# Will this change to a Trainium2 kernel pass its check?

The kernel runs 3 model parts in a row (wan, longf, mobilellm) on the 8 cores of one Trainium2 chip. It is written with Tile and Bass and kept as a source tree under src/, which a build step joins into one file. The check builds it, runs it in the instruction-level simulator with the race detector on, and compares the outputs with a reference. The source before the change passes.

## The change

~~~diff
--- a/src/common/attend.py
+++ b/src/common/attend.py
@@ -7,7 +7,7 @@
 def columns_of(k):
     return k.shape[1] if len(k.shape) == 2 else k.shape[1] * k.shape[2]
 class Attend:
-    def __init__(self, kit, s, units, wide, out_bank, heat=(), refill=(0, None), banks=(0, 1, 2), step=None):
+    def __init__(self, kit, s, units, wide, out_bank, heat=(), refill=(None, None), banks=(0, 1, 2), step=None):
         self.banks, self.step = banks, step or (lambda n, place: None)
         self.back = 2 if wide else len(banks)
         self.refill = refill
--- a/src/longf/attend.py
+++ b/src/longf/attend.py
@@ -28,7 +28,7 @@
             kit.nc.scalar.preload_act_table_set(EXP_SET)
             parts = Parts(kit, s)
             parts.begin()
-            pipe = Attend(kit, s, [unit(kit, s, parts, n) for n in range(2 * C.TILES)], False, lambda n: 5 + n // 2 % 2, banks=(0, 1), step=parts.step)
+            pipe = Attend(kit, s, [unit(kit, s, parts, n) for n in range(2 * C.TILES)], False, lambda n: 5 + n // 2 % 2, [(7, 0)] * 6 + [(7, 1)] * 7, banks=(0, 1), step=parts.step)
             pipe.run()
             parts.finish()
             pipe.finish(sb["l_q"], sb["l_k"], sb["l_v"], sb["upper"], sb["lower"])
--- a/src/longf/project.py
+++ b/src/longf/project.py
@@ -49,9 +49,11 @@
         self.values(1, 7)
         self.s.pe.after(*self.free[2])
     def step(self, n, place):
-        if place != "last" or n > 4:
+        if place != "last" or n > 5:
             return
-        if n < 2:
+        if n == 5:
+            self.s.pe.after(*self.free[7])
+        elif n < 2:
             bank = (2, 7)[n]
             self.s.pe.after(*self.free[bank])
             self.features(("l_k", "l_q")[n], 1, bank)
--- a/src/mobilellm/attend.py
+++ b/src/mobilellm/attend.py
@@ -33,7 +33,7 @@
         with section(kit, "mobilellm attention") as s:
             tiles = Tiles(kit, s)
             tiles.begin()
-            pipe = Attend(kit, s, [unit(kit, s, tiles, n) for n in range(12)], False, lambda n: place(n)[2], [(2, 2)] * 3 + [(2, 1)] * 12, (0, "m_send0"), (0, 1), tiles.step)
+            pipe = Attend(kit, s, [unit(kit, s, tiles, n) for n in range(12)], False, lambda n: place(n)[2], [(2, 2)] * 3 + [(2, 1)] * 12, banks=(0, 1), step=tiles.step)
             pipe.run()
             tiles.finish()
             pipe.finish(sb["m_qk"], sb["m_raw"], sb["lower"])
--- a/src/mobilellm/project.py
+++ b/src/mobilellm/project.py
@@ -68,6 +68,7 @@
         for i in range(4):
             self.copy(i)
         self.residual()
+        self.s.refill(upto="m_send0")
         self.sums(0)
         self.columns()
         for i in range(1, 4):
@@ -87,8 +88,6 @@
             self.add(n // 2 + 1)
         if n in (0, 2, 4) and place == "last":
             self.turn(n // 2 + 1)
-        if n == 6 and place == "last":
-            self.s.sp.after(self.s.pe)
     def finish(self):
         s, sb, ps = self.s, self.kit.sb, self.kit.ps
         s.finish(s.dve, sb["m_rstd"], sb["m_ra"], sb["m_rb"], sb["m_rot"], sb["m_cos2"], sb["m_sin2"], sb["m_yt"], sb["m_xt"], sb["m_raw"])
~~~

## Review

The change touches Attend's heat and refill arguments, a free[7] wait in longf, and a refill call in mobilellm. What does src/common/attend.py do with heat and refill?

~~~text
$ cat -n src/common/attend.py | sed -n '1,80p'
1	from src.common.base import ACT, ALU, AX
2	from src.common.warm import warm
3	class Unit:
4	    def __init__(self, q, keys, values, out, store, masks=(), ready=None):
5	        self.q, self.keys, self.values, self.out, self.store, self.masks, self.ready = q, keys, values, out, store, masks, ready
6	        self.width = 128 * len(values)
7	def columns_of(k):
8	    return k.shape[1] if len(k.shape) == 2 else k.shape[1] * k.shape[2]
9	class Attend:
10	    def __init__(self, kit, s, units, wide, out_bank, heat=(), refill=(0, None), banks=(0, 1, 2), step=None):
11	        self.banks, self.step = banks, step or (lambda n, place: None)
12	        self.back = 2 if wide else len(banks)
13	        self.refill = refill
14	        self.kit, self.s, self.units, self.wide, self.out_bank, self.heat = kit, s, units, wide, out_bank, heat
15	        self.probs, self.turns = (kit.sb[name + "_wide" * wide] for name in ("prob", "prob_t"))
16	        self.scored, self.topped, self.exped, self.ready, self.turned, self.emptied, self.mixed = ({} for _ in range(7))
17	        self.freed = {}
18	    def scores_at(self, n):
19	        return self.kit.pair(n % 2) if self.wide else self.kit.bank(self.banks[n % self.back])
20	    def turned_at(self, n):
21	        return self.kit.pair(2) if self.wide else self.kit.bank(3 + n % 2)
22	    def scores(self, n):
23	        pe, u = self.s.pe, self.units[n]
24	        if u.ready:
25	            pe.after(*u.ready())
26	        if n >= self.back:
27	            pe.after(self.s.act, self.exped[n - self.back])
28	        p, at = self.scores_at(n), 0
29	        for k in u.keys:
30	            width = columns_of(k)
31	            masks = [(b, m) for b, m in u.masks if at <= 128 * b < at + width]
32	            last = pe.engine.matmul(p[:, at:at + width], lhsT=u.q, rhs=k, start=True, stop=not masks)
33	            for j, (b, m) in enumerate(masks):
34	                last = pe.engine.matmul(p[:, 128 * b:128 * b + 128], lhsT=self.kit.sb["ident"][:], rhs=self.kit.sb[m][:], start=False, stop=j == len(masks) - 1)
35	            at += width
36	        self.scored[n] = pe.did(last)
37	    def column(self, n, j):
38	        return self.kit.sb["att_stat"][:, 4 * (n % 4) + j:4 * (n % 4) + j + 1]
39	    def top(self, n):
40	        dve, u = self.s.dve, self.units[n]
41	        dve.after(self.s.pe, self.scored[n])
42	        if n >= 4:
43	            dve.after(self.s.act, self.exped[n - 4])
44	        self.topped[n] = dve.did(dve.engine.tensor_reduce(out=self.column(n, 0), in_=self.scores_at(n)[:, 0:u.width], axis=AX.X, op=ALU.max, negate=True))
45	    def exp(self, n):
46	        act, u = self.s.act, self.units[n]
47	        act.after(self.s.dve, self.topped[n])
48	        if n >= 3:
49	            act.after(self.s.pe, self.turned[n - 3])
50	        if n >= 4:
51	            act.after(self.s.dve, self.ready[n - 4])
52	        self.exped[n] = act.did(act.engine.activation(self.prob(n), self.scores_at(n)[:, 0:u.width], ACT.Exp, bias=self.column(n, 0), accum_out=self.column(n, 1)))
53	    def prob(self, n):
54	        return self.probs[:, n % 3, 0:self.units[n].width]
55	    def diagonal(self, n):
56	        dve = self.s.dve
57	        dve.after(self.s.act, self.exped[n])
58	        if n >= 3:
59	            dve.after(self.s.pe, self.turned[n - 3])
60	        dve.did(dve.engine.reciprocal(out=self.column(n, 2), in_=self.column(n, 1)))
61	        dve.after(dve)
62	        diag = self.kit.sb["diag"][:, n % 3, :]
63	        self.ready[n] = dve.did(dve.engine.tensor_scalar(out=diag, in0=self.kit.sb["ident"][:], scalar1=self.column(n, 2), scalar2=None, op0=ALU.mult))
64	    def turn(self, n):
65	        pe, act, dve, u = self.s.pe, self.s.act, self.s.dve, self.units[n]
66	        pe.after(dve, self.ready[n])
67	        back = 1 if self.wide else 2
68	        if n >= back:
69	            for line, count in self.emptied[n - back]:
70	                pe.after(line, count)
71	        t, prob, ends = self.turned_at(n), self.prob(n), {}
72	        for b in range(u.width // 128):
73	            last = pe.engine.matmul(t[:, b * 128:(b + 1) * 128], lhsT=prob[:, b * 128:(b + 1) * 128], rhs=self.kit.sb["diag"][:, n % 3, :], start=True, stop=True)
74	            if b == 3:
75	                ends[512] = pe.did(last)
76	        ends[u.width] = self.turned[n] = ends.get(u.width) or pe.did(last)
77	        out = self.turns[:, n % 3, 0:u.width]
78	        split = [(act, 0, 512), (dve, 512, 1024)] if self.wide and n % 3 == 1 else [(act, 0, u.width)]
79	        self.emptied[n] = []
80	        for line, lo, hi in split:
~~~

Lines 1-80 of src/common/attend.py store heat and refill but do not yet use them; the default refill changes from (0, None) to (None, None). Where are both used in the rest of the file?

~~~text
$ cat -n src/common/attend.py | sed -n '80,150p'
80	        for line, lo, hi in split:
81	            if n >= 3:
82	                line.after(pe, self.mixed[n - 3])
83	            line.after(pe, ends[hi])
84	            copy = line.engine.activation(out[:, lo:hi], t[:, lo:hi], ACT.Copy) if line is act else line.engine.tensor_copy(out[:, lo:hi], t[:, lo:hi])
85	            self.emptied[n].append((line, line.did(copy)))
86	    def mix(self, n):
87	        pe, u = self.s.pe, self.units[n]
88	        bank = self.out_bank(n)
89	        if bank in self.freed:
90	            pe.after(self.s.dve, self.freed[bank])
91	        for line, count in self.emptied[n]:
92	            pe.after(line, count)
93	        blocks = len(u.values)
94	        for b, v in enumerate(u.values):
95	            rhs = self.turns[:, n % 3, b * 128:(b + 1) * 128]
96	            last = pe.engine.matmul(u.out, lhsT=v, rhs=rhs, start=b == 0, stop=b == blocks - 1)
97	        self.mixed[n] = pe.did(last)
98	        if u.store:
99	            self.s.dve.after(pe, self.mixed[n])
100	            self.freed[bank] = u.store(self.s.dve)
101	    def run(self):
102	        last = len(self.units) - 1
103	        for n in range(last + 4):
104	            for m in ([n] if self.back == 2 else [0, 1] if n == 0 else [n + 1]):
105	                if m <= last:
106	                    self.scores(m)
107	            if n == self.refill[0]:
108	                self.s.refill(self.s.pe, self.scored[n], self.refill[1])
109	            if n < len(self.heat):
110	                warm(self.kit, self.s, *self.heat[n])
111	            if 0 <= n - 1 <= last:
112	                self.exp(n - 1)
113	            if 0 <= n - 2 <= last:
114	                self.diagonal(n - 2)
115	            if n <= last:
116	                self.top(n)
117	            self.step(n, "middle")
118	            if 0 <= n - 2 <= last:
119	                self.turn(n - 2)
120	            if 0 <= n - 3 <= last:
121	                self.mix(n - 3)
122	            self.step(n, "last")
123	    def finish(self, *read):
124	        kit, s = self.kit, self.s
125	        s.finish(s.dve, kit.sb["att_stat"], kit.sb["diag"], *kit.ps, kit.sb["ident"], self.turns)
126	        s.finish(s.act, self.probs, self.turns, *kit.ps)
127	        s.finish(s.pe, self.probs, kit.sb["ident"], self.turns, *[kit.sb["heat"]] * bool(self.heat), *read)
~~~

Which lines of src/ define or call refill, and which of them take an upto or a load name such as m_send0?

~~~text
$ grep -rnE 'refill|m_send0|upto' src
src/wan/norm.py:78:        s.refill(dve, ready, "w_o5")
src/wan/output.py:12:        s.refill(pe, ends[0])
src/wan/up.py:36:                s.refill(pe, n)
src/mobilellm/up.py:23:        s.refill(*ready[C.BLOCKS])
src/mobilellm/attend.py:36:            pipe = Attend(kit, s, [unit(kit, s, tiles, n) for n in range(12)], False, lambda n: place(n)[2], [(2, 2)] * 3 + [(2, 1)] * 12, (0, "m_send0"), (0, 1), tiles.step)
src/common/lines.py:38:            self.refill()
src/common/lines.py:39:    def refill(self, line=None, n=None, upto=None):
src/common/lines.py:43:        while (slot := stream.free(upto)) is not None:
src/common/stream.py:46:    def free(self, upto):
src/common/stream.py:47:        ready = self.issued < min(self.at[upto] if upto else len(self.loads), self.released + RING_SLOTS)
src/common/attend.py:10:    def __init__(self, kit, s, units, wide, out_bank, heat=(), refill=(0, None), banks=(0, 1, 2), step=None):
src/common/attend.py:13:        self.refill = refill
src/common/attend.py:107:            if n == self.refill[0]:
src/common/attend.py:108:                self.s.refill(self.s.pe, self.scored[n], self.refill[1])
src/longf/output.py:22:        s.refill(upto="m_up2")
src/longf/project.py:44:        self.s.refill(self.s.pe)
src/longf/up.py:23:                s.refill(upto="m_up2")
~~~

The longf part is still open. What does step in src/longf/project.py do for each n, and which banks does free cover?

~~~text
$ cat -n src/longf/project.py | sed -n '1,80p'
1	from src.common.base import ACT
2	from src.longf import config as C
3	PARTS = ((0, 384), (384, 640))
4	def pieces(x, f, lo, hi):
5	    if lo == 0:
6	        yield 0, 128, x[:, :, f, C.MAIN:C.OWN]
7	        lo = 128
8	    yield lo, hi - lo, x[:, (lo - 128) // C.MAIN:(hi - 128) // C.MAIN, f, 0:C.MAIN]
9	class Parts:
10	    def __init__(self, kit, s):
11	        self.kit, self.s, self.w = kit, s, s.weights("l_qkv")
12	        self.emptied, self.copied, self.free = {}, {}, {}
13	    def copy(self, i):
14	        kit, dve = self.kit, self.s.dve
15	        src = C.slots(kit.sb["l_x"][:], i)
16	        out = kit.sb["l_xt"][:, :, 128 * i:128 * i + 128].rearrange("p f (r u) -> p r f u", r=src.shape[1])
17	        self.copied[i] = dve.did(kit.nc.vector.tensor_copy(out, src))
18	    def features(self, name, part, bank):
19	        kit, pe, act, a = self.kit, self.s.pe, self.s.act, int(name == "l_q")
20	        (lo, hi), p = PARTS[part], kit.bank(bank)
21	        for f in range(C.KT):
22	            for at, n, x in pieces(kit.sb["l_x"], f, lo, hi):
23	                last = kit.nc.tensor.matmul(p[:, at - lo:at - lo + n], lhsT=self.w[:, f, 1 - a, :], rhs=x, start=f == 0 and at == lo, stop=f == C.KT - 1, skip_group_check=True)
24	        act.after(pe, pe.did(last))
25	        bias = kit.sb["l_bq"][:] if a else kit.sb["l_vecs"][:, 1:2]
26	        out = kit.sb[name][:, lo:hi]
27	        n = act.did(kit.nc.scalar.activation(out, p[:, 0:hi - lo], ACT.Identity, scale=C.SCALE if a else 1.0, bias=bias))
28	        self.emptied[name, part] = self.free[bank] = (act, n)
29	    def values(self, i, bank):
30	        kit, pe, dve = self.kit, self.s.pe, self.s.dve
31	        p = kit.bank(bank)[:, 0:128]
32	        if bank in self.free:
33	            pe.after(*self.free[bank])
34	        pe.after(dve, self.copied[i])
35	        kit.nc.tensor.matmul(p, lhsT=kit.sb["ones_sq"][64:65, :], rhs=kit.sb["l_brow"][64:65, 0:128], start=True, stop=False)
36	        for f in range(C.KT):
37	            last = kit.nc.tensor.matmul(p, lhsT=kit.sb["l_xt"][:, f, 128 * i:128 * i + 128], rhs=self.w[:, f, 2, :], start=False, stop=f == C.KT - 1)
38	        dve.after(pe, pe.did(last))
39	        self.free[bank] = self.valued = (dve, dve.did(kit.nc.vector.tensor_copy(kit.sb["l_v"][:, i, :], p)))
40	    def begin(self):
41	        for i in range(2):
42	            self.copy(i)
43	        self.features("l_k", 0, 0)
44	        self.s.refill(self.s.pe)
45	        self.features("l_q", 0, 1)
46	        for i in range(2, C.TILES):
47	            self.copy(i)
48	        self.values(0, 2)
49	        self.values(1, 7)
50	        self.s.pe.after(*self.free[2])
51	    def step(self, n, place):
52	        if place != "last" or n > 4:
53	            return
54	        if n < 2:
55	            bank = (2, 7)[n]
56	            self.s.pe.after(*self.free[bank])
57	            self.features(("l_k", "l_q")[n], 1, bank)
58	        else:
59	            self.values(n, (2, 7, 2)[n - 2])
60	    def finish(self):
61	        s, sb = self.s, self.kit.sb
62	        s.keep("l_qkv")
63	        s.finish(s.dve, sb["l_v"], sb["l_xt"])
64	        s.finish(s.pe, sb["l_x"], sb["l_xt"], sb["ones_sq"], sb["l_brow"])
65	        s.finish(s.act, sb["l_k"], sb["l_q"], sb["l_vecs"], sb["l_bq"])
~~~

The mobilellm part is still open. What stands around residual, sums and step in src/mobilellm/project.py?

~~~text
$ cat -n src/mobilellm/project.py | sed -n '1,80p'
1	from src.common.base import ACT, ALU, EXP_SET, ds
2	from src.common.warm import warm
3	SUMS = (2, 5, 6, 4)
4	class Tiles:
5	    def __init__(self, kit, s):
6	        self.kit, self.s = kit, s
7	        self.copied, self.summed, self.emptied, self.added, self.turned, self.stored = ({} for _ in range(6))
8	    def copy(self, i):
9	        kit, line = self.kit, self.s.act if i >= 2 else self.s.dve
10	        dst = kit.sb["m_xt"][:, :, 128 * i:128 * i + 128].rearrange("p f (r u) -> p r f u", r=2)
11	        src = kit.sb["m_yt"][:, 2 * i:2 * i + 2, :, :]
12	        self.copied[i] = (line, line.did(kit.nc.scalar.activation(dst, src, ACT.Copy) if line is self.s.act else kit.nc.vector.tensor_copy(dst, src)))
13	    def sums(self, i):
14	        kit, pe = self.kit, self.s.pe
15	        pe.after(*self.copied[i])
16	        for k in range(6):
17	            last = kit.nc.tensor.matmul(kit.bank(SUMS[i])[:, 0:320], lhsT=kit.sb["m_xt"][:, k, 128 * i:128 * i + 128], rhs=kit.sb["m_wqkv"][:, k, :], start=k == 0, stop=k == 5)
18	        self.summed[i] = pe.did(last)
19	    def columns(self):
20	        kit, pe, dve = self.kit, self.s.pe, self.s.dve
21	        row, p = kit.sb["m_r_all"][:].rearrange("p r u -> p (r u)"), kit.bank(3)[:, 0:4]
22	        for i in range(4):
23	            last = kit.nc.tensor.matmul(p[:, i:i + 1], lhsT=row[0:1, 128 * i:128 * i + 128], rhs=kit.sb["ident_f"][0:1, 0:1], start=True, stop=True)
24	        dve.after(pe, pe.did(last))
25	        self.s.act.after(dve, dve.did(kit.nc.vector.tensor_copy(kit.sb["m_rstd"][:], p)))
26	    def empty(self, i):
27	        kit, act = self.kit, self.s.act
28	        act.after(self.s.pe, self.summed[i])
29	        self.emptied[i] = act.did(kit.nc.scalar.activation(kit.sb["m_raw"][:, i, :], kit.bank(SUMS[i])[:, 0:320], ACT.Copy, scale=kit.sb["m_rstd"][:, i:i + 1]))
30	    def rotate(self, i):
31	        nc, sb, dve = self.kit.nc, self.kit.sb, self.s.dve
32	        heads = lambda x: x.rearrange("p (h e) -> p h e", h=4)
33	        x, a, b = heads(sb["m_raw"][:, i, 0:256]), heads(sb["m_ra"][:, i % 2, :]), heads(sb["m_rb"][:, i % 2, :])
34	        dve.after(self.s.act, self.emptied[i])
35	        dve.did(nc.vector.tensor_tensor(out=a, in0=x, in1=sb["m_cos2"][:, i, :].unsqueeze(1).to_broadcast([128, 4, 64]), op=ALU.mult))
36	        for half in range(2):
37	            to, frm = slice(32 * half, 32 * half + 32), slice(32 - 32 * half, 64 - 32 * half)
38	            sin = sb["m_sin2"][:, i, to].unsqueeze(1).to_broadcast([128, 4, 32])
39	            dve.did(nc.vector.tensor_tensor(out=b[:, :, to], in0=x[:, :, frm], in1=sin, op=ALU.mult))
40	    def add(self, i):
41	        nc, sb, dve = self.kit.nc, self.kit.sb, self.s.dve
42	        a, b = (sb[name][:, i % 2, :].rearrange("p (h e) -> p h e", h=4) for name in ("m_ra", "m_rb"))
43	        rot, twice = sb["m_rot"][:, i, :, :], lambda v: v[:, 3:4, :].to_broadcast([128, 2, 64])
44	        dve.after(dve)
45	        dve.did(nc.vector.tensor_tensor(out=rot[:, 0:2, :], in0=a[:, 0:2, :], in1=b[:, 0:2, :], op=ALU.add))
46	        dve.did(nc.vector.tensor_tensor(out=rot[:, 2:4, :], in0=twice(a), in1=twice(b), op=ALU.add))
47	        self.added[i] = dve.did(nc.vector.tensor_tensor(out=rot[:, 4:6, :], in0=a[:, 2:4, :], in1=b[:, 2:4, :], op=ALU.add))
48	    def turn(self, i):
49	        kit, pe, act = self.kit, self.s.pe, self.s.act
50	        pe.after(self.s.dve, self.added[i])
51	        if i:
52	            pe.after(act, self.stored[i - 1])
53	        p, flat = kit.bank16(7)[:, 0:384], kit.sb["m_rot"][:, i, :, :].rearrange("p h e -> p (h e)")
54	        for j in range(3):
55	            last = kit.nc.tensor.transpose(p[:, 128 * j:128 * j + 128], flat[:, 128 * j:128 * j + 128], kit.sb["ident"][:])
56	        act.after(pe, pe.did(last))
57	        self.stored[i] = act.did(kit.nc.scalar.activation(kit.sb["m_qk"][:, i, :, :], p.rearrange("p (a b) -> p a b", a=3), ACT.Copy))
58	    def residual(self):
59	        s, sb, pid = self.s, self.kit.sb, self.kit.pid_sp
60	        half = pid % 2
61	        for i in (1, 3):
62	            s.sp.after(*self.copied[i])
63	        parts = [(sb["m_yo"][:, lo:hi, :], sb["m_xt"][:, ds(at, hi - lo), ds(pid // 2 * 128, 128)]) for lo, hi, at in ((0, 2, half * 4), (2, 5, half * -2 + 2))]
64	        s.load("load_j", sb["m_yo"], parts, reads=[sb["m_xt"]])
65	    def begin(self):
66	        self.kit.nc.scalar.preload_act_table_set(EXP_SET)
67	        warm(self.kit, self.s, 5, 17)
68	        for i in range(4):
69	            self.copy(i)
70	        self.residual()
71	        self.sums(0)
72	        self.columns()
73	        for i in range(1, 4):
74	            self.sums(i)
75	        for i in range(3):
76	            self.empty(i)
77	        self.rotate(0)
78	        self.add(0)
79	        self.turn(0)
80	        self.empty(3)
~~~

In Attend.run (src/common/attend.py lines 107-110) refill is called at n equal to refill[0] with the count scored[n], and warm is called at each n below len(heat). With (None, None) the refill call does not fire; heat does not depend on it. How does refill in src/common/lines.py order a load against its slot's last reader when line and n are absent?

~~~text
$ cat -n src/common/lines.py | sed -n '1,80p'
1	from contextlib import contextmanager
2	class Line:
3	    def __init__(self, engine, sem):
4	        self.engine, self.sem, self.n = engine, sem, 0
5	    def did(self, inst, by=1):
6	        inst.then_inc(self.sem, by)
7	        self.n += by
8	        return self.n
9	    def after(self, line, n=None):
10	        self.engine.wait_ge(line.sem, line.n if n is None else n)
11	class Section:
12	    def __init__(self, kit):
13	        nc, sem = kit.nc, kit.sems
14	        self.kit, self.done, self.loaded, self.read, self.groups = kit, {}, {}, {}, {}
15	        self.pe, self.dve, self.act = Line(nc.tensor, sem["pe"]), Line(nc.vector, sem["dve"]), Line(nc.scalar, sem["act"])
16	        self.pool, self.sp = Line(nc.gpsimd, sem["pool"]), Line(nc.sync, sem["sp"])
17	    def finish(self, line, *tensors, n=None):
18	        self.done.setdefault((line.sem, line.n if n is None else n), []).extend(t[:] for t in tensors)
19	    def load(self, group, tensor, parts, engine=None, reads=()):
20	        engine = engine or self.kit.nc.sync
21	        sem = self.kit.sems[group]
22	        entry = self.groups.setdefault(group, [sem, 0, []])
23	        for dst, src in parts:
24	            engine.dma_start(out=dst, in_=src).then_inc(sem, 16)
25	            entry[1] += 16
26	        entry[2] += [tensor, *reads]
27	    def weights(self, name, line=None):
28	        stream = self.kit.stream
29	        slot = stream.slot(name)
30	        if slot in self.loaded:
31	            (line or self.pe).engine.wait_ge(stream.sems[slot], self.loaded[slot])
32	        return stream.get(name)
33	    def drop(self, name, line=None, n=None, hold=False):
34	        stream, line = self.kit.stream, line or self.pe
35	        self.read[stream.slot(name)] = (line, line.n if n is None else n)
36	        stream.release(name)
37	        if not hold:
38	            self.refill()
39	    def refill(self, line=None, n=None, upto=None):
40	        stream = self.kit.stream
41	        if line:
42	            self.sp.after(line, n)
43	        while (slot := stream.free(upto)) is not None:
44	            if slot in self.read:
45	                self.sp.after(*self.read[slot])
46	            self.loaded[slot] = stream.issue(self.loaded.get(slot, 0))
47	    def prefetch(self, count):
48	        stream = self.kit.stream
49	        for _ in range(count):
50	            slot = stream.free(None)
51	            self.loaded[slot] = stream.issue()
52	    def keep(self, *names):
53	        stream = self.kit.stream
54	        for name in names:
55	            self.read[stream.slot(name)] = (self.pe, self.pe.n)
56	    def close(self):
57	        stream = self.kit.stream
58	        for slot, (line, n) in self.read.items():
59	            if slot not in self.loaded:
60	                self.finish(line, stream.slots[slot], n=n)
61	        for line in (self.pe, self.dve, self.act, self.pool, self.sp):
62	            if line.n:
63	                self.done.setdefault((line.sem, line.n), [])
64	        for sem, n, tensors in self.groups.values():
65	            self.done.setdefault((sem, n), []).extend(t[:] for t in tensors)
66	        for slot, n in self.loaded.items():
67	            self.done.setdefault((stream.sems[slot], n), []).append(stream.slots[slot][:])
68	@contextmanager
69	def section(kit, name):
70	    s = Section(kit)
71	    with kit.tc.tile_critical(name=name, done=s.done):
72	        yield s
73	        s.close()
~~~

Lines 43-46 of src/common/lines.py loop on stream.free(upto). How does src/common/stream.py decide that a slot is free, and which loads precede m_send0?

~~~text
$ cat -n src/common/stream.py | sed -n '1,80p'
1	from src.common.arena import RING_SLOTS, SLOT_BYTES
2	class Load:
3	    def __init__(self, name, shape, parts, whole=False):
4	        size = 2
5	        for d in shape:
6	            size *= d
7	        assert size <= SLOT_BYTES, (name, size)
8	        self.name, self.shape, self.parts, self.whole = name, shape, parts, whole
9	PIECE = 512
10	WHOLE = 1537
11	def pieces(dst, src):
12	    n = dst.shape[-1]
13	    parts = -(-n // PIECE)
14	    if parts == 1 or n % parts or n >= WHOLE:
15	        return [(dst, src)]
16	    size = n // parts
17	    at = (slice(None),) * (len(dst.shape) - 1)
18	    return [(dst[(*at, slice(i * size, (i + 1) * size))], src[(*at, slice(i * size, (i + 1) * size))]) for i in range(parts)]
19	def block(name, src, shape, whole=False):
20	    return Load(name, shape, lambda view: [(view, src)], whole)
21	class Stream:
22	    def __init__(self, kit, loads):
23	        self.nc, self.slots, self.loads = kit.nc, kit.sb.ring, loads
24	        self.at = {load.name: i for i, load in enumerate(loads)}
25	        assert len(self.at) == len(loads)
26	        self.issued, self.released = 0, 0
27	        self.sems = [kit.tc.alloc_semaphore(f"slot{i}") for i in range(RING_SLOTS)]
28	    def view(self, i):
29	        load = self.loads[i]
30	        n = 1
31	        for d in load.shape:
32	            n *= d
33	        flat = self.slots[i % RING_SLOTS][:, 0:n]
34	        dims = " ".join(f"d{j}" for j in range(len(load.shape)))
35	        return flat.rearrange(f"p ({dims}) -> p {dims}", **{f"d{j}": d for j, d in enumerate(load.shape)})
36	    def issue(self, count=0):
37	        i = self.issued
38	        load = self.loads[i]
39	        for dst, src in (piece for pair in load.parts(self.view(i)) for piece in ([pair] if load.whole else pieces(*pair))):
40	            self.nc.sync.dma_start(out=dst, in_=src).then_inc(self.sems[i % RING_SLOTS], 16)
41	            count += 16
42	        self.issued += 1
43	        return count
44	    def slot(self, name):
45	        return self.at[name] % RING_SLOTS
46	    def free(self, upto):
47	        ready = self.issued < min(self.at[upto] if upto else len(self.loads), self.released + RING_SLOTS)
48	        return self.issued % RING_SLOTS if ready else None
49	    def release(self, name):
50	        assert self.at[name] == self.released, (name, self.loads[self.released].name)
51	        self.released += 1
52	    def get(self, name):
53	        i = self.at[name]
54	        assert self.released <= i < self.issued, (name, i, self.released, self.issued)
55	        return self.view(i)
~~~

Stream.free allows issue up to released plus RING_SLOTS, and not past upto or the end of the loads. Without a line, Section.refill adds a wait only if the slot is in this section's read dict. Section hazards to settle: H1 slot overwrite in mobilellm, H2 sp running without its pe wait, H3 bank 7 in longf. The heat entries (7, 0) and (7, 1) reach warm. What does warm write, and does it wait on anything?

~~~text
$ cat -n src/common/warm.py | sed -n '1,60p'
1	def warm(kit, s, bank, count):
2	    for _ in range(count):
3	        kit.nc.tensor.matmul(kit.bank(bank), lhsT=kit.sb["ident"][:], rhs=kit.sb["heat"][:], start=True, stop=True)
~~~

The longf caller is still to be seen. Which banks, heat tensor and finish lists does src/longf/attend.py use, and what does its pipeline order before?

~~~text
$ cat -n src/longf/attend.py | sed -n '1,60p'
1	from src.common.attend import Attend, Unit
2	from src.common.base import EXP_SET
3	from src.common.exchange import scatter
4	from src.common.lines import section
5	from src.common.rows import OWN, pad
6	from src.longf import config as C
7	from src.longf.project import Parts
8	def unit(kit, s, parts, n):
9	    sb, (i, h) = kit.sb, divmod(n, 2)
10	    lo, hi = max(0, i - 1), min(C.TILES - 1, i + 1)
11	    part, tile = slice(64 * h, 64 * h + 64), slice(128 * i, 128 * i + 128)
12	    o = kit.bank(5 + i % 2)
13	    masks = [(0, "upper")] * (i > 0) + [(hi - lo, "lower")] * (i < C.TILES - 1)
14	    def store(dve):
15	        out = C.slots(sb["l_mix"][:].rearrange("p (r u) -> p r u", u=OWN), i)
16	        return dve.did(dve.engine.tensor_copy(out, o[:, 0:128].rearrange("p (r u) -> p r u", r=out.shape[1])))
17	    return Unit(
18	        q=sb["l_q"][part, tile], keys=[sb["l_k"][part, 128 * lo:128 * hi + 128]], values=[sb["l_v"][:, b, part] for b in range(lo, hi + 1)],
19	        out=o[part, 0:128], store=store if h else None, masks=masks,
20	        ready=None if h else lambda: parts.emptied["l_q", 0 if i < 2 else 1],
21	    )
22	def run(kit):
23	    sb = kit.sb
24	    with section(kit, "longf pad") as s:
25	        pad(s, s.dve, sb["l_mix_all"])
26	    with scatter(kit, [(sb["l_mix_all"][:, 0:8 * OWN].rearrange("p (r u) -> p r u", u=OWN), sb["l_mix"][:])], "R p (S u) -> S p R u"):
27	        with section(kit, "longf attention") as s:
28	            kit.nc.scalar.preload_act_table_set(EXP_SET)
29	            parts = Parts(kit, s)
30	            parts.begin()
31	            pipe = Attend(kit, s, [unit(kit, s, parts, n) for n in range(2 * C.TILES)], False, lambda n: 5 + n // 2 % 2, banks=(0, 1), step=parts.step)
32	            pipe.run()
33	            parts.finish()
34	            pipe.finish(sb["l_q"], sb["l_k"], sb["l_v"], sb["upper"], sb["lower"])
35	            s.finish(s.dve, sb["l_mix"])
~~~

H3 closes on PE order: warm at n 6 to 12 follows the free[7] wait at n 5. H1 and H2 stay open. Which docs lines describe entry to tile_critical, done, and semaphore reuse?

~~~text
$ grep -rnE 'tile_critical|critical section|done=' docs
(library or docs, not printed)
~~~

H1 also needs which loads are released before mobilellm attention. Which lines of src/longf keep, drop, refill or set TILES?

~~~text
$ grep -rnE 'TILES|drop\(|keep\(|refill|Load\(|block\(' src/longf
src/longf/down.py:21:            last = nc.tensor.matmul(banks[c], lhsT=wide_block(sb["l_hid"], k * OWN), rhs=views[k // 4][:, k % 4, 384 * c:384 * c + 384], start=False, stop=k == C.HT - 1)
src/longf/down.py:24:                s.drop(f"l_down{k // 4}", hold=True)
src/longf/config.py:1:T, D, HID, OWN, MAIN, TILES, KT, GROUPS = 640, 768, 3072, 80, 64, 5, 6, 6
src/longf/output.py:18:                last = nc.tensor.matmul(banks[c], lhsT=wide_block(sb["l_mix_all"], OWN * r), rhs=views[r // 4][:, r % 4, 384 * c:384 * c + 384], start=False, stop=r == C.GROUPS - 1)
src/longf/output.py:20:        s.drop("l_o0", hold=True)
src/longf/output.py:21:        s.drop("l_o1", hold=True)
src/longf/output.py:22:        s.refill(upto="m_up2")
src/longf/project.py:44:        self.s.refill(self.s.pe)
src/longf/project.py:46:        for i in range(2, C.TILES):
src/longf/project.py:62:        s.keep("l_qkv")
src/longf/plan.py:2:from src.longf.config import D, HT, KT, OWN, T, TILES
src/longf/plan.py:11:    ("l_q", [128, T], BF, "l_qkv", "l_attn"), ("l_k", [128, T], BF, "l_qkv", "l_attn"), ("l_v", [128, TILES, 128], BF, "l_qkv", "l_attn"),
src/longf/up.py:22:                s.drop(f"l_up{m // 4}", hold=True)
src/longf/up.py:23:                s.refill(upto="m_up2")
src/longf/weights.py:10:    out.append(Load("l_qkv", (KT, 3, 128), qkv))
src/longf/weights.py:12:    out += [block("l_o0", w[:, 0:4, :], (4, D)), block("l_o1", w[:, 4:6, :], (2, D))]
src/longf/weights.py:13:    out += [block(f"l_up{i}", rows(ins["longf_w_up"][:, 512 * i:512 * i + 512]), (KT, 512)) for i in range(6)]
src/longf/weights.py:14:    out += [block(f"l_down{i}", rows(ins["longf_w_down"][512 * i:512 * i + 512, :]), (4, D)) for i in range(6)]
src/longf/attend.py:10:    lo, hi = max(0, i - 1), min(C.TILES - 1, i + 1)
src/longf/attend.py:13:    masks = [(0, "upper")] * (i > 0) + [(hi - lo, "lower")] * (i < C.TILES - 1)
src/longf/attend.py:31:            pipe = Attend(kit, s, [unit(kit, s, parts, n) for n in range(2 * C.TILES)], False, lambda n: 5 + n // 2 % 2, banks=(0, 1), step=parts.step)
~~~

The docs grep pointed to 02-tile.md lines 118 to 160. TILES is 5, so longf has 10 units and 13 steps. With done=, which accesses does an engine wait for at entry, and what must hold for the listed values?

~~~text
$ cat -n docs/trainium-docs/programming-models/02-tile.md | sed -n '116,175p'
(library or docs, not printed)
~~~

With done=, Tile puts a body instruction behind earlier work on the tensors that it accesses (02-tile.md line 153). Section.close lists a read slot at its reader's count if the section has not loaded it, and a loaded slot under its load semaphore, so H1 closes if the slot readers are listed. src/longf/down.py and src/longf/up.py drop each of their own slots at a pe count. The question left is whether the run agrees.

## Verdict

1. The change adds heat on bank 7 in longf, drops the default refill, issues the mobilellm ring loads in begin, and removes two kinds of sp wait on pe.
2. Bank 7, longf: values(3, 7) runs at n 3 and dve copies it out, recorded in free[7]. PE waits for that at n 5, place last; heat with a count above 0 runs at n 6 to 12. Attend uses banks 0, 1, 3 to 6 and values(4, 2) uses bank 2, so nobody else holds bank 7.
3. The section's end: the warm of n 12 precedes mix(9) on PE, dve stores after mixed[9], and the dve count listed with kit.ps covers it. heat is listed for pe.
4. Default refill: no load is released after the refill in Parts.begin, so the old one at n 0 issued nothing. None equals no n.
5. Ring overwrite, mobilellm: this section has no drop before the refill. The readers are in earlier sections; close lists the slots, and Tile makes the DMA wait (02-tile.md line 153). This risk weighs most and is closed.
6. Removed sp wait at n 6: it guards no tile. Later code that depends on how the body uses a listed tile waits for the listed value (02-tile.md line 153), and residual keeps its waits on copied and its place ahead of the loads.
7. Semaphores: increments are unchanged in kind. No cycle: the dve copy of values(3, 7) waits only on earlier PE work. The kernel likely passes.

Forecast: passes.

## The check

~~~text
tile_stack_wan_longf_mobilellm.py: 50 modules, 2299 lines
Relative error of output 0 in the simulator: 2.557e-03
Relative error of output 1 in the simulator: 4.870e-03
Relative error of output 2 in the simulator: 6.203e-03
1 passed
~~~

## What the pass rests on

The check passed, as the verdict said. The free[7] wait at n 5 is not the load-bearing one: turn(2) at n 4 already waits for ready[2], which dve counts after the copy of values(3, 7). Safety rests more on the six zero entries in the heat list. Does the run fail when the fifth and sixth entries, n 4 and n 5, also heat bank 7?

The six zero entries in the longf heat list keep the warm matmuls off bank 7 until its last projection has been copied out. values(3, 7) runs on PE at n 3, place last, and dve copies it. With four zeros, the warm of n 4 stands on PE directly behind scores(4), which waits for act alone: exped[2] and emptied l_q part 1, both issued before that copy. turn(2), which waits for dve, comes later. The warm should overwrite bank 7 with nothing ordering it against the dve read.

~~~diff
--- a/src/longf/attend.py
+++ b/src/longf/attend.py
@@ -28,7 +28,7 @@
             kit.nc.scalar.preload_act_table_set(EXP_SET)
             parts = Parts(kit, s)
             parts.begin()
-            pipe = Attend(kit, s, [unit(kit, s, parts, n) for n in range(2 * C.TILES)], False, lambda n: 5 + n // 2 % 2, [(7, 0)] * 6 + [(7, 1)] * 7, banks=(0, 1), step=parts.step)
+            pipe = Attend(kit, s, [unit(kit, s, parts, n) for n in range(2 * C.TILES)], False, lambda n: 5 + n // 2 % 2, [(7, 0)] * 4 + [(7, 1)] * 9, banks=(0, 1), step=parts.step)
             pipe.run()
             parts.finish()
             pipe.finish(sb["l_q"], sb["l_k"], sb["l_v"], sb["upper"], sb["lower"])
~~~

The run fails with PsumBankConflict on ps3, bank 7, in the longf attention section: a PE matmul write from src/common/warm.py line 3 against the dve tensor_copy read at src/longf/project.py line 39.

~~~text
tile_stack_wan_longf_mobilellm.py: 50 modules, 2299 lines
E   concourse.bass_interp.WorkerRaceCondition: Worker process crashed during simulation: 1 (exit code 1), 2 (exit code 1), 3 (exit code 1), 4 (exit code 1), 5 (exit code 1), 6 (exit code 1), 7 (exit code 1), 8 (exit code 1)
E   Worker 1 raised bass_rust.PsumBankConflict: PSUM bank conflict (core 0): PE WRITE(ps3) and the earlier DVE READ(ps3) both use PSUM bank 7, partitions 0-31, and nothing orders them: the earlier instruction is DVE instruction #251 and engine PE is only synchronized with DVE instructions through #249. Two engines may not access one 2048-byte PSUM bank within the same 32-partition quadrant at the same time, reads included and whether or not their bytes overlap (here partitions 0-127 on DVE and 0-127 on PE): the bank is one single-ported RAM per partition and the hardware does not arbitrate. On trn2 the NEFF runs to completion and NRT reports TRAINIUM_NC_ERROR_TYPE_PSUM_COLLISION (NRT_EXEC_COMPLETED_WITH_ERR, code 1004), a colliding read can return corrupted data and a colliding Activation or DVE write is mostly dropped; measured for every pairing of a PE write, an Activation read or write and a DVE read or write in one block, clean across quadrants and across banks. Order the two with a semaphore wait, or put them on different banks. (neuron-cc's scheduler fences such pairs, in a pas
E   Prior Instruction I-4261 : DVE TensorCopy wait:S[pe]>=222 out=[dt.bfloat16@timed_kernel/l_v_217_set+384:[[640, 128], [1, 128]]] in=[dt.float32@ps3_set+512:[[1024, 128], [1, 128]]]  update:S[dve]++1 layer=timed_kernel
E   Current Instruction I-4267 :  PE Matmult out=[dt.float32@ps3_set+512:[[1024, 128], [1, 512]]] in=[dt.bfloat16@timed_kernel/heat_136_set:[[512, 128], [1, 512]], dt.bfloat16@timed_kernel/ident_138_set:[[128, 128], [1, 128]]] start_tensor_calc=True stop_tensor_calc=True tile_size=(128, 128) tile_position=(0, 0)  layer=timed_kernel
E   Prior READ AP: PhysicalAccessPattern(ap=[[1024, 128], [1, 128]], offset=512, dtype=dt.float32, dynamic_ap_info=None, memref='ps3', memsetref='ps3_set', shape_register=None, bass_ap=None)
E   Current WRITE AP: PhysicalAccessPattern(ap=[[1024, 128], [1, 512]], offset=512, dtype=dt.float32, dynamic_ap_info=None, memref='ps3', memsetref='ps3_set', shape_register=None, bass_ap=None)
E   Prior Instruction Traceback:
E     File "test_sim_stack_wan_longf_mobilellm.py", line 1161, in test_tile_stack_wan_longf_mobilellm
E       _rtest()
E     File "test_sim_stack_wan_longf_mobilellm.py", line 867, in test_tile_stack_wan_longf_mobilellm
E       _ret = tile_stack_wan_longf_mobilellm_kernel(tc, ins, outs)
E     File "src/main.py:7, in tile_stack_wan_longf_mobilellm_kernel
E       schedule__run(tc, ins, outs)
E     File "src/schedule.py:118, in schedule__run
E       y0_hi = schedule__longf_layer(kit)
E     File "src/schedule.py:71, in schedule__longf_layer
E       longf_attend__run(kit)
E     File "src/longf/attend.py:32, in longf_attend__run
E       pipe.run()
E     File "src/common/attend.py:122, in run
E       self.step(n, "last")
E     File "src/longf/project.py:61, in step
E       self.values(n, (2, 7, 2)[n - 2])
E     File "src/longf/project.py:39, in values
E       self.free[bank] = self.valued = (dve, dve.did(kit.nc.vector.tensor_copy(kit.sb["l_v"][:, i, :], p)))
E   Current Instruction Traceback:
E     File "test_sim_stack_wan_longf_mobilellm.py", line 1161, in test_tile_stack_wan_longf_mobilellm
E       _rtest()
E     File "test_sim_stack_wan_longf_mobilellm.py", line 867, in test_tile_stack_wan_longf_mobilellm
E       _ret = tile_stack_wan_longf_mobilellm_kernel(tc, ins, outs)
E     File "src/main.py:7, in tile_stack_wan_longf_mobilellm_kernel
E       schedule__run(tc, ins, outs)
E     File "src/schedule.py:118, in schedule__run
E       y0_hi = schedule__longf_layer(kit)
E     File "src/schedule.py:71, in schedule__longf_layer
E       longf_attend__run(kit)
E     File "src/longf/attend.py:32, in longf_attend__run
E       pipe.run()
E     File "src/common/attend.py:110, in run
E       common_warm__warm(self.kit, self.s, *self.heat[n])
E     File "src/common/warm.py:3, in common_warm__warm
E       kit.nc.tensor.matmul(kit.bank(bank), lhsT=kit.sb["ident"][:], rhs=kit.sb["heat"][:], start=True, stop=True)
E   (The other workers' errors are in this exception's `raised`, and on stderr.)
1 failed
~~~

## Why

In src/longf/attend.py the heat list of the change starts with six zeros, so warm first writes bank 7 at n 6. The last projection there, values(3, 7), is issued at n 3, and dve copies it out. Among the PE waits that cover this copy and come before that warm are these two: turn(2) at n 4 waits for ready[2], which dve counts after the copy, and step waits for free[7] at n 5. With four zeros the warm of n 4 came before both, and the run failed with PsumBankConflict on ps3, bank 7. The runs isolate neither wait, nor the refill changes. In longf attention, PE writes that reused bank 7 held where a PE wait covering the preceding read of it came first, and the one placed ahead of such a wait failed.

Read before the verdict: src/common/attend.py:1-80, src/common/attend.py:80-150, src/longf/project.py:1-80, src/mobilellm/project.py:1-80, src/common/lines.py:1-80, src/common/stream.py:1-80, src/common/warm.py:1-60, src/longf/attend.py:1-60, docs/trainium-docs/programming-models/02-tile.md:116-175.
